# Will this change to a Trainium2 kernel pass its check?

The kernel runs 3 model parts in a row (wan, longf, mobilellm) on the 8 cores of one Trainium2 chip. It is written with Tile and Bass and kept as a source tree under src/, which a build step joins into one file. The check builds it, runs it in the instruction-level simulator with the race detector on, and compares the outputs with a reference. The source before the change passes.

## The change

~~~diff
--- a/src/common/rows.py
+++ b/src/common/rows.py
@@ -2,7 +2,9 @@
 OWN = 80
 def turn_rows(kit, s, dsts, src, banks, ready):
     pe = s.pe
-    for j, dst in enumerate(dsts):
+    for j in range(len(ready)):
+        dst, at = (dsts[j], 0) if len(dsts) > 1 else (dsts[0], 3 * j)
+        out = dst[:, at:at + 3, :]
         p = kit.bank16(banks[j])[:, 0:3 * OWN]
         pe.after(s.dve, ready[j])
         for f in range(3):
@@ -10,7 +12,7 @@
         line = s.act if j % 2 else s.dve
         line.after(pe, pe.did(last))
         view = p.rearrange("p (a b) -> p a b", a=3)
-        line.did(line.engine.activation(dst[:], view, ACT.Copy) if line is s.act else line.engine.tensor_copy(dst[:], view))
+        line.did(line.engine.activation(out, view, ACT.Copy) if line is s.act else line.engine.tensor_copy(out, view))
         s.finish(line, dst, kit.ps[banks[j] // 2])
 def wide_block(src, at, rows=128):
     return src[0:rows, at:at + 128]
--- a/src/longf/rows.py
+++ b/src/longf/rows.py
@@ -110,7 +110,7 @@
         rsqrt(s, st[:, 19:20], st[:, 18:19], "eps6", 1.0 / 1152)
         dve.after(act)
         ready = [dve.did(nc.vector.tensor_scalar(out=sb["m_y"][:, cut], in0=sb["y1"][:, cut], scalar1=st[:, 19:20], scalar2=None, op0=ALU.mult)) for cut in (slice(0, 384), slice(384, 768))]
-        turn_rows(kit, s, [sb["m_ys0"], sb["m_ys1"]], sb["m_y"], (2, 3), ready)
+        turn_rows(kit, s, [sb["m_ys"]], sb["m_y"], (2, 3), ready)
         s.finish(dve, sb["y1"], sb["l_z"], sb["l_x1"], sb["l_gm"], sb["l_bm"], sb["l_stat"], sb["m_y"], kit.ps[0])
         s.finish(act, sb["l_sq"], sb["eps5"], sb["eps6"], sb["y1"])
         s.finish(pe, sb["l_hid"], sb["ident"], sb["ones_sq"], sb["l_brow"], sb["m_y"], sb["heat"], kit.ps[2])
--- a/src/mobilellm/attention.py
+++ b/src/mobilellm/attention.py
@@ -22,10 +22,11 @@
     nc, sb = kit.nc, kit.sb
     with section(kit, "mobilellm projections") as s:
         pe, dve, act = s.pe, s.dve, s.act
-        warm(kit, s, 7, 28)
+        warm(kit, s, 7, 24)
+        copied = []
         for f in range(6):
-            dve.did(nc.vector.tensor_copy(sb["m_xt"][:, f, :, :], token_major(sb[f"m_yt{f // 3}"][:])[:, f % 3, :, :]))
-        pe.after(dve)
+            line, dst, src = (dve, act)[f % 2], sb["m_xt"][:, f, :, :], token_major(sb["m_yt"][:])[:, f, :, :]
+            copied.append((line, line.did(nc.scalar.activation(dst, src, ACT.Copy) if line is act else nc.vector.tensor_copy(dst, src))))
         x = sb["m_xt"][:].rearrange("p f r u -> p f (r u)")
         free, ends = {}, []
         turns = (("m_qa", 0, 128), ("m_k", 256, 128), ("m_qb", 128, 64))
@@ -41,6 +42,8 @@
                 pe.after(dve, free[i - 2])
             at = C.FIRST + 128 * i
             for k in range(C.KT):
+                if i == 0 and k < 6:
+                    pe.after(*copied[k])
                 last = nc.tensor.matmul(p, lhsT=x[:, k % 6, at:at + 128], rhs=sb["m_wqkv"][:, k, :], start=k == 0, stop=k == C.KT - 1)
             act.after(pe, pe.did(last))
             n = act.did(nc.scalar.activation(sb["m_v"][:, i, :], p[:, 256:320], ACT.Copy))
@@ -59,8 +62,8 @@
             else:
                 dve.did(nc.vector.tensor_scalar(out=sb[name][:], in0=src, scalar1=C.SCALE, scalar2=None, op0=ALU.mult))
             s.finish(line, sb[name], kit.ps[(4 + j) // 2])
-        s.finish(dve, sb["m_ra"], sb["m_rb"], sb["m_rot"], sb["m_cos2"], sb["m_sin2"], sb["m_yt0"], sb["m_yt1"], sb["m_xt"], kit.ps[0])
-        s.finish(act, sb["m_v"], kit.ps[0])
+        s.finish(dve, sb["m_ra"], sb["m_rb"], sb["m_rot"], sb["m_cos2"], sb["m_sin2"], sb["m_yt"], sb["m_xt"], kit.ps[0])
+        s.finish(act, sb["m_v"], kit.ps[0], sb["m_yt"], sb["m_xt"])
         s.finish(pe, sb["m_xt"], sb["m_wqkv"], sb["m_rot"], sb["ident"], sb["heat"], kit.ps[3])
 def unit(kit, n):
     sb, (i, h) = kit.sb, divmod(n, 3)
--- a/src/mobilellm/config.py
+++ b/src/mobilellm/config.py
@@ -9,15 +9,15 @@
     ("m_wqkv", [128, KT, 320], BF, "l_up", "m_qkv"), ("m_wffn", [128, KT, 768], BF, "l_out", "m_up"),
     ("m_cos", [128, 4, 32], BF, "l_o", "l_up"), ("m_sin", [128, 4, 32], BF, "l_o", "l_up"),
     ("m_cos2", [128, 4, 64], BF, "l_up", "m_qkv"), ("m_sin2", [128, 4, 64], BF, "l_up", "m_qkv"),
-    ("m_y", [OWN, 768], BF, "l_down", "l_down"), *((f"m_ys{j}", [128, 3, OWN], BF, "l_down", "m_in") for j in range(2)), *((f"m_yt{j}", [128, 8, 3, OWN], BF, "l_down", "m_qkv") for j in range(2)),
+    ("m_y", [OWN, 768], BF, "l_down", "l_down"), ("m_ys", [128, 6, OWN], BF, "l_down", "m_in"), ("m_yt", [128, 8, 6, OWN], BF, "l_down", "m_qkv"),
     ("m_xt", [128, 6, 8, OWN], BF, "m_qkv", "m_qkv"),
     ("m_ra", [128, 2, 256], BF, "m_qkv", "m_qkv"), ("m_rb", [128, 2, 256], BF, "m_qkv", "m_qkv"), ("m_rot", [128, 4, 6, 64], BF, "m_qkv", "m_qkv"),
     ("m_qa", [128, T], BF, "m_qkv", "m_attn"), ("m_qb", [64, T], BF, "m_qkv", "m_attn"), ("m_k", [128, T], BF, "m_qkv", "m_attn"),
     ("m_v", [128, 4, 64], BF, "m_qkv", "m_attn"),
     ("m_mix", [128, 2, 640], BF, "l_up", "m_o"), ("m_mix_all", [128, 16 * OWN + 48], BF, "m_attn", "m_o"),
-    ("m_x1", [OWN, D], F32, "m_o", "m_out"), ("m_sq", [OWN, D], BF, "m_o", "m_o"), ("m_h", [OWN, D], BF, "m_o", "m_o"), *((f"m_hs{j}", [128, 3, OWN], BF, "m_o", "m_up") for j in range(3)),
-    *((f"m_ht{j}", [128, 8, 3, OWN], BF, "m_o", "m_up") for j in range(3)), ("m_sg", [128, 3, T], BF, "m_up", "m_up"), ("m_hid", [128, 3, T], BF, "m_up", "m_down"),
-    *((f"m_part{j}", [128, 3, 640], BF, "m_down", "m_out") for j in range(3)), *((f"m_part_all{j}", [128, 24 * OWN + 48], BF, "m_down", "m_out") for j in range(3)),
+    ("m_x1", [OWN, D], F32, "m_o", "m_out"), ("m_sq", [OWN, D], BF, "m_o", "m_o"), ("m_h", [OWN, D], BF, "m_o", "m_o"), ("m_hs", [128, KT, OWN], BF, "m_o", "m_up"),
+    ("m_ht", [128, 8, KT, OWN], BF, "m_o", "m_up"), ("m_sg", [128, 3, T], BF, "m_up", "m_up"), ("m_hid", [128, 3, T], BF, "m_up", "m_down"),
+    *((f"m_part{j}", [128, 8, 3, OWN], BF, "m_down", "m_out") for j in range(3)), *((f"m_part_all{j}", [128, 24 * OWN + 48], BF, "m_down", "m_out") for j in range(3)),
     *((f"y2_{c}", [OWN, 384], BF, "m_out", "m_out") for c in range(3)), *((f"y2_all{c}", [OWN, 8, 384], BF, "m_out", "m_out") for c in range(3)),
 ]
 def loads(kit):
--- a/src/mobilellm/enter.py
+++ b/src/mobilellm/enter.py
@@ -16,7 +16,7 @@
         s.finish(s.dve, sb["m_cos"], sb["m_sin"], sb["m_cos2"], sb["m_sin2"], sb["m_mix"])
 def spread(kit):
     flat = lambda x, dims: x[:].rearrange(f"{dims} f u -> {dims} (f u)")
-    gather(kit, [(flat(kit.sb[f"m_yt{j}"], "p r"), flat(kit.sb[f"m_ys{j}"], "p")) for j in range(2)], "R p f -> S p R f")
+    gather(kit, [(flat(kit.sb["m_yt"], "p r"), flat(kit.sb["m_ys"], "p"))], "R p f -> S p R f")
 def fold_attention(kit):
     sb = kit.sb
     with section(kit, "mobilellm gain a") as s:
--- a/src/mobilellm/rows.py
+++ b/src/mobilellm/rows.py
@@ -36,18 +36,18 @@
         rsqrt(s, st[:, 4:5], st[:, 3:4], "eps6", 1.0 / C.D)
         dve.after(act)
         ready = [dve.did(nc.vector.tensor_scalar(out=sb["m_h"][:, cut(c)], in0=sb["m_x1"][:, cut(c)], scalar1=st[:, 4:5], scalar2=None, op0=ALU.mult)) for c in range(3)]
-        turn_rows(kit, s, [sb[f"m_hs{j}"] for j in range(3)], sb["m_h"], (3, 4, 5), ready)
+        turn_rows(kit, s, [sb["m_hs"]], sb["m_h"], (3, 4, 5), ready)
         s.finish(dve, sb["m_x1"], sb["y1"], sb["l_stat"], sb["m_h"], kit.ps[0], kit.ps[1])
         s.finish(act, sb["m_sq"], sb["m_x1"], sb["eps6"])
         s.finish(pe, sb["m_mix_all"], sb["m_h"], sb["ident"], sb["heat"], kit.ps[3])
     flat = lambda x, dims: x[:].rearrange(f"{dims} f u -> {dims} (f u)")
-    gather(kit, [(flat(sb[f"m_ht{j}"], "p r"), flat(sb[f"m_hs{j}"], "p")) for j in range(3)], "R p f -> S p R f")
+    gather(kit, [(flat(sb["m_ht"], "p r"), flat(sb["m_hs"], "p"))], "R p f -> S p R f")
 def up(kit):
     nc, sb = kit.nc, kit.sb
     with section(kit, "mobilellm up") as s:
         pe, dve, act = s.pe, s.dve, s.act
         freed = {}
-        warm(kit, s, 4, 24)
+        warm(kit, s, 4, 20)
         for m in range(3):
             banks = [kit.bank(2 * (m % 2) + a) for a in range(2)]
             if m >= 2:
@@ -55,8 +55,8 @@
             for a in range(2):
                 for lo, hi in ((0, 32), (32, 512)):
                     for k in range(C.KT):
-                        w, x = sb["m_wffn"][:, k, 384 * a + 128 * m:384 * a + 128 * m + 128], sb[f"m_ht{k // 3}"]
-                        rhs = x[:, 1, k % 3, 48:80] if hi == 32 else x[:, 2:8, k % 3, :]
+                        w, x = sb["m_wffn"][:, k, 384 * a + 128 * m:384 * a + 128 * m + 128], sb["m_ht"]
+                        rhs = x[:, 1, k, 48:80] if hi == 32 else x[:, 2:8, k, :]
                         last = nc.tensor.matmul(banks[a][:, lo:hi], lhsT=w, rhs=rhs, start=k == 0, stop=k == C.KT - 1)
                 n = pe.did(last)
                 if a == 0:
@@ -66,12 +66,12 @@
             dve.after(act)
             freed[m] = dve.did(nc.vector.tensor_tensor(out=sb["m_hid"][:, m, :], in0=banks[1], in1=sb["m_sg"][:, m, :], op=ALU.mult))
         s.finish(dve, sb["m_hid"], sb["m_sg"], kit.ps[0], kit.ps[1])
-        s.finish(pe, sb["heat"], kit.ps[2], sb["ident"], sb["m_wffn"], *(sb[f"m_ht{j}"] for j in range(3)))
+        s.finish(pe, sb["heat"], kit.ps[2], sb["ident"], sb["m_wffn"], sb["m_ht"])
 def down(kit):
     nc, sb = kit.nc, kit.sb
     with section(kit, "mobilellm down") as s:
         pe, dve, act = s.pe, s.dve, s.act
-        zeroed = {j: s.pool.did(nc.gpsimd.memset(sb[f"m_part{j}"][:, :, 0:C.FIRST], 0.0)) for j in range(3)}
+        zeroed = {j: s.pool.did(nc.gpsimd.memset(sb[f"m_part{j}"][:, 0:2, :, :], 0.0)) for j in range(3)}
         for j in range(3):
             pad(s, s.pool, sb[f"m_part_all{j}"])
         w = [s.weights(f"m_down{i}") for i in range(2)]
@@ -82,9 +82,11 @@
                 pe.after(*freed[m - 4])
             for k in range(3):
                 last = nc.tensor.matmul(p, lhsT=w[k // 2][:, k % 2, 128 * m:128 * m + 128], rhs=sb["m_hid"][:, k, :], start=k == 0, stop=k == 2)
-            line, out = (act, dve)[m % 2], sb[f"m_part{m // 3}"][:, m % 3, C.FIRST:]
+            line, out = (act, dve)[m % 2], sb[f"m_part{m // 3}"][:, :, m % 3, :]
             line.after(pe, pe.did(last))
-            freed[m] = (line, line.did(nc.scalar.activation(out, p, ACT.Copy) if line is act else nc.vector.tensor_copy(out, p)))
+            line.after(s.pool, zeroed[m // 3])
+            for dst, src in ((out[:, 1, 48:80], p[:, 0:32]), (out[:, 2:8, :], p[:, 32:512].rearrange("p (r u) -> p r u", u=OWN))):
+                freed[m] = (line, line.did(nc.scalar.activation(dst, src, ACT.Copy) if line is act else nc.vector.tensor_copy(dst, src)))
             s.finish(line, sb[f"m_part{m // 3}"], n=freed[m][1])
         for j in range(3):
             s.finish(s.pool, sb[f"m_part{j}"], n=zeroed[j])
@@ -93,8 +95,8 @@
         s.finish(act, kit.ps[2], kit.ps[3])
         s.finish(dve, kit.ps[2], kit.ps[3])
         s.finish(pe, sb["m_hid"])
-    dst = [sb[f"m_part_all{j}"][:, 0:24 * OWN].rearrange("p (r m u) -> p r m u", r=8, u=OWN) for j in range(3)]
-    scatter(kit, [(dst[j], sb[f"m_part{j}"][:]) for j in range(3)], "R p m (S u) -> S p R m u")
+    dst = [sb[f"m_part_all{j}"][:, 0:24 * OWN].rearrange("p (r f) -> p r f", r=8) for j in range(3)]
+    scatter(kit, [(dst[j], sb[f"m_part{j}"][:].rearrange("p s m u -> p s (m u)")) for j in range(3)], "R p S f -> S p R f")
 def total(kit):
     nc, sb = kit.nc, kit.sb
     with section(kit, "mobilellm total") as s:
--- a/src/schedule.py
+++ b/src/schedule.py
@@ -37,19 +37,19 @@
     nc = kit.nc
     consts.build(kit)
     begin(kit)
-    mod.first(kit)
+    norm.measure(kit)
     small_loads(kit)
-    nc.scalar.preload_act_table_set(EXP_SET)
     norm.run(kit)
     norm.rope_tables(kit)
     qkv.queries(kit)
     qkv.keys(kit)
     qkv.values(kit)
+    mod.second(kit)
     qkv.turned_keys(kit)
     qkv.turned_queries(kit)
     late_loads(kit)
+    mod.spread(kit)
     w_attention.run(kit)
-    mod.spread(kit)
     output.run(kit)
     query.run(kit)
     cross.run(kit)
--- a/src/wan/config.py
+++ b/src/wan/config.py
@@ -18,8 +18,8 @@
     ("cond_row", [1, 384], BF, "w_mod", "w_mod"), ("cond", [128, 3], BF, "w_mod", "w_attn"),
     ("vec_rows", [90, 128], BF, "w_mod", "w_mod"), ("vecs", [128, 90], F32, "w_mod", "w_up"),
     ("mod_a", [128, 12], F32, "w_mod", "w_mod"), ("mod_a_row", [12, 128], F32, "w_mod", "w_ln"), ("mod_a_rows", [12, 8, 128], F32, "w_mod", "w_ln"),
-    ("mod_b", [128, 24], F32, "w_qkv", "w_qkv"), ("mod_b_row", [24, 128], F32, "w_qkv", "w_attn"), ("mod_b_rows", [24, 8, 128], F32, "w_qkv", "w_mix"),
-    ("gate_rows", [12, 2, 128], BF, "w_mix", "w_o"),
+    ("mod_b", [128, 24], F32, "w_qkv", "w_qkv"), ("mod_b_row", [24, 128], F32, "w_qkv", "w_attn"), ("mod_b_rows", [24, 8, 128], F32, "w_qkv", "w_attn"),
+    ("gate_rows", [12, 2, 128], BF, "w_qkv", "w_attn"),
     ("mod", [128, 72], F32, "w_mod", "w_co"),
     ("mem", [128, D], BF, "w_mod", "w_qkv"), ("mem_t", [128, KT, 128], BF, "w_qkv", "w_qkv"),
     ("mk", [128, G], BF, "w_qkv", "w_qkv"), ("memkv", [128, 6, 128], BF, "w_qkv", "w_attn"),
@@ -41,7 +41,7 @@
     ("prob", [128, 3, 1024], BF, "w_attn", "m_attn"), ("prob_t", [128, 3, 1024], BF, "w_attn", "m_attn"),
     ("diag", [128, 3, 128], BF, "w_attn", "m_attn"), ("att_stat", [128, 16], F32, "w_attn", "m_attn"),
     *((f"mix{h}", [128, 8, 64], BF, "w_attn", "w_mix") for h in range(3)), *((f"mix_all{h}", [128, 8, 64], BF, "w_attn", "w_o") for h in range(3)),
-    ("x_own", [128, D], BF, "w_qkv", "w_o"), ("gate2", [128, D], BF, "w_mix", "w_o"), ("gate5", [128, D], BF, "w_mix", "w_down"),
+    ("x_own", [128, D], BF, "w_qkv", "w_o"), ("gate2", [128, D], BF, "w_attn", "w_o"), ("gate5", [128, D], BF, "w_attn", "w_down"),
     ("x1", [128, D], F32, "w_o", "w_co"), ("x1_b", [128, D], BF, "w_o", "w_o"), *((f"x1_t{c}", [128, 4, 128], BF, "w_o", "w_cq") for c in range(3)),
     ("q2", [128, D], BF, "w_cq", "w_cq"), *((f"q2_t{c}", [128, 4, 128], BF, "w_cq", "w_cross") for c in range(3)), ("cq", [128, 4], F32, "w_cq", "w_cross"),
     ("p2", [128, H, 256], BF, "w_cross", "w_cross"), ("p2_t", [128, 2 * H, 128], BF, "w_cross", "w_cross"),
--- a/src/wan/mod.py
+++ b/src/wan/mod.py
@@ -34,27 +34,29 @@
             out = psum[:, n * t:n * t + n]
             last = kit.nc.tensor.matmul(out, lhsT=rows[:, 2 * g + t, :], rhs=kit.sb["ident_f"][0:n, 0:n], start=g == 0, stop=g == 3)
     return s.pe.did(last)
-def first(kit):
-    nc, sb = kit.nc, kit.sb
-    with section(kit, "wan modulation a") as s:
-        pe, dve, act = s.pe, s.dve, s.act
-        cond, vecs = kit.bank(7)[:, 0:3], kit.bank16(6)[:, 0:90]
-        for k in range(3):
-            last = nc.tensor.matmul(cond[:, k:k + 1], lhsT=sb["cond_row"][0:1, k * 128:k * 128 + 128], rhs=sb["ones_sq"][0:1, 0:1], start=True, stop=True)
-        act.after(pe, pe.did(last))
-        act.did(nc.scalar.activation(sb["cond"][:], cond, ACT.Silu))
-        pe.did(nc.tensor.transpose(vecs, sb["vec_rows"][:, :], sb["ident"][0:90, 0:90]))
-        dve.after(pe)
-        dve.did(nc.vector.tensor_copy(sb["vecs"][:], vecs))
-        s.finish(dve, sb["vecs"])
-        pe.after(act)
-        cols, rows = kit.bank(5)[:, 0:12], kit.bank(4)[0:12, 0:128]
-        partial(kit, s, ["w_mod_a0", "w_mod_a1"], 2, 12, cols)
-        rows_out(kit, s, sb["mod_a"][:], cols, sb["mod_a_row"][:], rows)
-        s.finish(dve, sb["mod_a"], sb["mod_a_row"], kit.ps[3], kit.ps[2])
-        s.finish(pe, sb["cond_row"], sb["vec_rows"], sb["cond"], sb["ident"], sb["ident_f"], sb["ones_sq"])
-        s.finish(act, kit.ps[3])
-    gather(kit, [(sb["mod_a_rows"][:], sb["mod_a_row"][:])], "R p f -> S p R f")
+def vectors(kit, s):
+    nc, sb, (pe, dve, act) = kit.nc, kit.sb, (s.pe, s.dve, s.act)
+    cond, vecs = kit.bank(7)[:, 0:3], kit.bank16(6)[:, 0:90]
+    for k in range(3):
+        last = nc.tensor.matmul(cond[:, k:k + 1], lhsT=sb["cond_row"][0:1, k * 128:k * 128 + 128], rhs=sb["ones_sq"][0:1, 0:1], start=True, stop=True)
+    act.after(pe, pe.did(last))
+    act.did(nc.scalar.activation(sb["cond"][:], cond, ACT.Silu))
+    s.finish(act, kit.ps[3])
+    pe.did(nc.tensor.transpose(vecs, sb["vec_rows"][:, :], sb["ident"][0:90, 0:90]))
+    dve.after(pe)
+    dve.did(nc.vector.tensor_copy(sb["vecs"][:], vecs))
+    s.finish(dve, sb["vecs"], kit.ps[3])
+    pe.after(act)
+    s.finish(pe, sb["cond_row"], sb["vec_rows"], sb["ident"], sb["ones_sq"])
+def first(kit, s):
+    sb = kit.sb
+    cols, rows = kit.bank(5)[:, 0:12], kit.bank(4)[0:12, 0:128]
+    partial(kit, s, ["w_mod_a0", "w_mod_a1"], 2, 12, cols)
+    rows_out(kit, s, sb["mod_a"][:], cols, sb["mod_a_row"][:], rows)
+    s.finish(s.dve, sb["mod_a"], sb["mod_a_row"], kit.ps[2])
+    s.finish(s.pe, sb["cond"], sb["ident_f"])
+def spread_first(kit):
+    gather(kit, [(kit.sb["mod_a_rows"][:], kit.sb["mod_a_row"][:])], "R p f -> S p R f")
 def apply_first(kit, s, psum):
     nc, sb = kit.nc, kit.sb
     add_up(kit, s, sb["mod_a_rows"], psum)
--- a/src/wan/norm.py
+++ b/src/wan/norm.py
@@ -1,9 +1,8 @@
-from src.common.base import ACT, ALU
+from src.common.base import ACT, ALU, EXP_SET
 from src.common.lines import section
 from src.common.norms import moments, normalize, rsqrt, stats
 from src.common.warm import warm
-from src.wan import config as C
-from src.wan.mod import apply_first
+from src.wan import config as C, mod
 from src.wan.tokens import half
 def load(kit, s, piece, engine, pid):
     x = kit.sb[f"x_half{piece}"]
@@ -11,76 +10,79 @@
 def load_rope(kit, s, engine, pid):
     for name in ("cos", "sin"):
         s.load("load_d", kit.sb[name], half(kit.sb[name], kit.ins[f"wan_{name}"], pid % 2, 0, 4), engine)
-def run(kit):
+def tile(kit, i):
+    return kit.sb[f"x_half{i // 2}"][:, i % 2, :]
+def measure(kit):
     nc, sb = kit.nc, kit.sb
-    with section(kit, "wan first norm") as s:
-        pe, dve, act = s.pe, s.dve, s.act
+    with section(kit, "wan modulation a, norm") as s:
+        act, dve = s.act, s.dve
         st = [sb["ln_stat"][:, 21 * i:21 * i + 21] for i in range(C.TILES)]
-        normal, turned, emptied = {}, {}, {}
-        tile = lambda i: sb[f"x_half{i // 2}"][:, i % 2, :]
-        def measure(i):
+        ends = {}
+        def look(i):
             for c in range(3):
-                stats(s, tile(i), st[i], c, 3)
+                stats(s, tile(kit, i), st[i], c, 3)
             moments(s, st[i], 3)
             act.after(dve)
             rsqrt(s, st[i][:, 20:21], st[i][:, 19:20], "eps6")
-        def divide(i, n):
-            dve.after(act, n)
-            normal[i] = normalize(s, tile(i), tile(i), st[i][:, 18:19], st[i][:, 20:21])
+            ends[i] = act.n
+        def divide(i):
+            dve.after(act, ends[i])
+            normalize(s, tile(kit, i), tile(kit, i), st[i][:, 18:19], st[i][:, 20:21])
+        mod.vectors(kit, s)
+        nc.scalar.preload_act_table_set(EXP_SET)
+        warm(kit, s, 2, 8)
+        look(0)
+        look(1)
+        divide(0)
+        divide(1)
+        s.finish(dve, sb["x_half0"])
+        mod.first(kit, s)
+        look(2)
+        look(3)
+        divide(2)
+        divide(3)
+        s.finish(dve, sb["x_half1"])
+        s.finish(act, sb["ln_stat"], sb["eps6"])
+        s.finish(s.pe, sb["heat"], kit.ps[1])
+    mod.spread_first(kit)
+def run(kit):
+    nc, sb = kit.nc, kit.sb
+    with section(kit, "wan norm turned") as s:
+        pe, dve, act = s.pe, s.dve, s.act
+        turned, emptied = {}, {}
         def turn(b, k):
             j = 12 * b + k
             p = kit.bank16(j % 4)[:, 0:256]
             if j >= 4:
                 pe.after(*emptied[j - 4])
             for a in range(2):
-                i = 2 * b + a
-                last = nc.tensor.transpose(p[:, a * 128:(a + 1) * 128], tile(i)[:, k * 128:(k + 1) * 128], sb["ident"][:])
+                last = nc.tensor.transpose(p[:, a * 128:(a + 1) * 128], tile(kit, 2 * b + a)[:, k * 128:(k + 1) * 128], sb["ident"][:])
             turned[j] = pe.did(last)
         def modulate(b, k):
             j = 12 * b + k
             p, out = kit.bank16(j % 4)[:, 0:256], sb[f"h_t{b}"][:, k, :]
             scale, shift = sb["mod"][:, 12 + k:13 + k], sb["mod"][:, k:k + 1]
-            line = (act, dve)[k % 2]
+            line = act if k % 3 == 0 else dve
             line.after(pe, turned[j])
             if line is dve:
                 n = dve.did(nc.vector.tensor_scalar(out=out, in0=p, scalar1=scale, scalar2=shift, op0=ALU.mult, op1=ALU.add))
             else:
                 n = act.did(nc.scalar.activation(out, p, ACT.Identity, scale=scale, bias=shift))
             emptied[j] = (line, n)
-            if k >= C.KT - 2:
+            if k >= C.KT - 3:
                 s.finish(line, sb[f"h_t{b}"])
-        measure(0)
-        a0 = act.n
-        measure(1)
-        divide(0, a0)
-        divide(1, act.n)
         warm(kit, s, 4, 8)
-        ready = apply_first(kit, s, kit.bank(7)[:, 0:24])
+        ready = mod.apply_first(kit, s, kit.bank(7)[:, 0:24])
         act.after(dve, ready)
-        pe.after(dve, normal[1])
-        for k in range(4):
+        for k in range(3):
             turn(0, k)
-        measure(2)
-        a2 = act.n
-        for k in range(C.KT):
-            modulate(0, k)
-            if k + 4 < C.KT:
-                turn(0, k + 4)
-            if k == 5:
-                measure(3)
-                a3 = act.n
-        divide(2, a2)
-        divide(3, a3)
-        pe.after(dve, normal[3])
-        for k in range(C.KT):
-            turn(1, k)
-            if k >= 3:
-                modulate(1, k - 3)
-        for k in range(C.KT - 3, C.KT):
-            modulate(1, k)
+        for j in range(24):
+            modulate(j // 12, j % 12)
+            if j + 3 < 24:
+                turn((j + 3) // 12, (j + 3) % 12)
         s.finish(pe, sb["x_half0"], sb["x_half1"], sb["ident"], sb["ident_f"], sb["mod_a_rows"], sb["heat"], kit.ps[2])
         s.finish(dve, sb["mod"], sb["vecs"], kit.ps[0], kit.ps[1], kit.ps[3])
-        s.finish(act, sb["ln_stat"], sb["eps6"], kit.ps[1], kit.ps[0])
+        s.finish(act, kit.ps[1], kit.ps[0])
 def rope_tables(kit):
     nc, sb = kit.nc, kit.sb
     with section(kit, "wan rotary tables") as s:
--- a/src/wan/qkv.py
+++ b/src/wan/qkv.py
@@ -2,7 +2,7 @@
 from src.common.exchange import gather, swap
 from src.common.lines import section
 from src.common.norms import rsqrt
-from src.wan import config as C, memkv, mod
+from src.wan import config as C, memkv
 from src.wan.bias import bias_row
 QUERIES, KEYS = 0, 1
 def project(kit, s, name, i, psum):
@@ -118,6 +118,5 @@
         s.finish(s.act, sb["memkv"], kit.ps[3])
         s.finish(s.dve, sb["diag8"], sb["diag_m"], sb["rstd"])
         s.finish(s.pe, sb["rot"], sb["mk"], sb["ident"])
-    mod.second(kit)
     memkv.share(kit)
 
~~~

## Review

The change moves the Wan modulation and norm sections, merges the m_ys, m_yt, m_hs and m_ht tiles, and shifts tile lifetimes. Which files make up src, so that placement and sections can be opened?

~~~text
$ wc -l src/*
     1 src/NAME
   206 src/build.py
    53 src/common/arena.py
   119 src/common/attend.py
    27 src/common/base.py
    27 src/common/consts.py
    45 src/common/exchange.py
    73 src/common/lines.py
    15 src/common/norms.py
    21 src/common/rows.py
    54 src/common/stream.py
     3 src/common/warm.py
    59 src/longf/attention.py
    37 src/longf/config.py
    46 src/longf/enter.py
   118 src/longf/rows.py
     7 src/main.py
    88 src/mobilellm/attention.py
    46 src/mobilellm/config.py
    37 src/mobilellm/enter.py
   119 src/mobilellm/rows.py
   116 src/schedule.py
    26 src/wan/attention.py
    19 src/wan/bias.py
    77 src/wan/config.py
   102 src/wan/cross.py
    47 src/wan/cross_output.py
    89 src/wan/ffn.py
    48 src/wan/memkv.py
    94 src/wan/mod.py
    90 src/wan/norm.py
    27 src/wan/output.py
   122 src/wan/qkv.py
    31 src/wan/query.py
    25 src/wan/tokens.py
    37 src/wan/wide.py
  2151 total
~~~

The listing shows 36 files, 34 of them besides NAME and build.py, with src/common/arena.py and lines.py as the likely homes of placement and waits. How does src/common/lines.py define section, after, did, finish and load?

~~~text
$ cat -n src/common/lines.py | sed -n '1,73p'
1	from contextlib import contextmanager
2	class Line:
3	    def __init__(self, engine, sem):
4	        self.engine, self.sem, self.n = engine, sem, 0
5	    def did(self, inst, by=1):
6	        inst.then_inc(self.sem, by)
7	        self.n += by
8	        return self.n
9	    def after(self, line, n=None):
10	        self.engine.wait_ge(line.sem, line.n if n is None else n)
11	class Section:
12	    def __init__(self, kit):
13	        nc, sem = kit.nc, kit.sems
14	        self.kit, self.done, self.loaded, self.read, self.groups = kit, {}, {}, {}, {}
15	        self.pe, self.dve, self.act = Line(nc.tensor, sem["pe"]), Line(nc.vector, sem["dve"]), Line(nc.scalar, sem["act"])
16	        self.pool, self.sp = Line(nc.gpsimd, sem["pool"]), Line(nc.sync, sem["sp"])
17	    def finish(self, line, *tensors, n=None):
18	        self.done.setdefault((line.sem, line.n if n is None else n), []).extend(t[:] for t in tensors)
19	    def load(self, group, tensor, parts, engine=None):
20	        engine = engine or self.kit.nc.sync
21	        sem = self.kit.sems[group]
22	        entry = self.groups.setdefault(group, [sem, 0, []])
23	        for dst, src in parts:
24	            engine.dma_start(out=dst, in_=src).then_inc(sem, 16)
25	            entry[1] += 16
26	        entry[2].append(tensor)
27	    def weights(self, name, line=None):
28	        stream = self.kit.stream
29	        slot = stream.slot(name)
30	        if slot in self.loaded:
31	            (line or self.pe).engine.wait_ge(stream.sems[slot], self.loaded[slot])
32	        return stream.get(name)
33	    def drop(self, name, line=None, n=None, hold=False):
34	        stream, line = self.kit.stream, line or self.pe
35	        self.read[stream.slot(name)] = (line, line.n if n is None else n)
36	        stream.release(name)
37	        if not hold:
38	            self.refill()
39	    def refill(self, line=None, n=None):
40	        stream = self.kit.stream
41	        if line:
42	            self.sp.after(line, n)
43	        while (slot := stream.free()) is not None:
44	            if slot in self.read:
45	                self.sp.after(*self.read[slot])
46	            self.loaded[slot] = stream.issue(self.loaded.get(slot, 0))
47	    def prefetch(self, count):
48	        stream = self.kit.stream
49	        for _ in range(count):
50	            slot = stream.free()
51	            self.loaded[slot] = stream.issue()
52	    def keep(self, *names):
53	        stream = self.kit.stream
54	        for name in names:
55	            self.read[stream.slot(name)] = (self.pe, self.pe.n)
56	    def close(self):
57	        stream = self.kit.stream
58	        for slot, (line, n) in self.read.items():
59	            if slot not in self.loaded:
60	                self.finish(line, stream.slots[slot], n=n)
61	        for line in (self.pe, self.dve, self.act, self.pool, self.sp):
62	            if line.n:
63	                self.done.setdefault((line.sem, line.n), [])
64	        for sem, n, tensors in self.groups.values():
65	            self.done.setdefault((sem, n), []).extend(t[:] for t in tensors)
66	        for slot, n in self.loaded.items():
67	            self.done.setdefault((stream.sems[slot], n), []).append(stream.slots[slot][:])
68	@contextmanager
69	def section(kit, name):
70	    s = Section(kit)
71	    with kit.tc.tile_critical(name=name, done=s.done):
72	        yield s
73	        s.close()
~~~

The listing names src/common/arena.py with 53 lines, and the change alters several lifetimes in the config tables. How does src/common/arena.py place tiles by first and last stage, and what happens when two lifetimes meet?

~~~text
$ cat -n src/common/arena.py | sed -n '1,53p'
1	from src.common.base import BF, F32, U8, nbytes
2	ARENA_BYTES = 206 * 1024
3	RING_SLOTS, SLOT_BYTES = 18, 6144
4	PAD = 64
5	FAR = 5
6	def round_up(n):
7	    return (n + PAD - 1) // PAD * PAD
8	def plan(rows, stages, base):
9	    for far in range(FAR, 0, -1):
10	        out = place(rows, stages, base, far)
11	        if not isinstance(out, str):
12	            return out
13	    raise AssertionError(out)
14	def place(rows, stages, base, far):
15	    at = {s: i for i, s in enumerate(stages)}
16	    size_of = lambda r: round_up(nbytes(r[1], r[2]))
17	    life = lambda r: at[r[4]] - at[r[3]] + 1
18	    todo = sorted(rows, key=lambda r: (life(r) < len(stages), -life(r) * size_of(r), r[0]))
19	    placed, out = [], {}
20	    for name, shape, dtype, first, last in todo:
21	        lo, hi, size = at[first], at[last], round_up(nbytes(shape, dtype))
22	        assert lo <= hi and name not in out, name
23	        best = None
24	        for offset in sorted({0, *(o + s for o, s, _, _ in placed), *(o - size for o, _, _, _ in placed)}):
25	            if offset < 0 or offset + size > base:
26	                continue
27	            gap = far
28	            for o, s, a, b in placed:
29	                if o < offset + size and offset < o + s:
30	                    gap = min(gap, a - hi if a > hi else lo - b)
31	            if gap > 0 and (best is None or gap > best[0]):
32	                best = (gap, offset)
33	        if not best:
34	            return f"{name}: no {size} bytes at {first}..{last}"
35	        placed.append((best[1], size, lo, hi))
36	        out[name] = (best[1], shape, dtype)
37	    return out
38	class Arena:
39	    def __init__(self, ctx, nc, rows, stages):
40	        region = ctx.enter_context(nc.sbuf_tensor("arena", [128, ARENA_BYTES], U8))
41	        base = nc.lookup_mloc(region).addr
42	        self.ring = [
43	            nc.alloc_sbuf_tensor_at(f"ring{i}", [128, SLOT_BYTES // 2], BF, offset=base + i * SLOT_BYTES)
44	            for i in range(RING_SLOTS)
45	        ]
46	        above = base + RING_SLOTS * SLOT_BYTES
47	        self.of = {
48	            name: nc.alloc_sbuf_tensor_at(name, list(shape), dtype, offset=above + offset)
49	            for name, (offset, shape, dtype) in plan(rows, stages, ARENA_BYTES - RING_SLOTS * SLOT_BYTES).items()
50	        }
51	        self.ps = [ctx.enter_context(nc.psum_tensor(f"ps{i}", [128, 1024], F32)) for i in range(4)]
52	    def __getitem__(self, name):
53	        return self.of[name]
~~~

Section.done keys tensors by semaphore and count, the waits of lines.py use wait_ge on per-engine semaphores or, for weights, on those of the stream slots, and the arena places by stage lifetimes. How do load, partial, rows_out, first and second in src/wan/mod.py wait and write?

~~~text
$ cat -n src/wan/mod.py | sed -n '1,80p'
1	from src.common.base import ACT, ALU, BF
2	from src.common.exchange import gather
3	from src.common.lines import section
4	from src.wan import config as C
5	def load(kit, s):
6	    sb, ins, act = kit.sb, kit.ins, kit.nc.scalar
7	    s.load("load_a", sb["cond_row"], [(sb["cond_row"][:], ins["wan_cond"][:, :])], act)
8	    rows, blocks = sb["vec_rows"], lambda x: x.rearrange("(a b) -> a b", b=128)
9	    s.load("load_a", rows, [
10	        (rows[0:72, :], blocks(ins["wan_b_mod"][:])), (rows[72:89, :], blocks(ins["wan_b_up"][0:2176])),
11	        (rows[89:90, :], blocks(ins["wan_b_up"][2112:2240])),
12	    ], act)
13	def partial(kit, s, names, per, blocks, psum):
14	    views = [s.weights(n) for n in names]
15	    for b in range(blocks):
16	        for k in range(3):
17	            w = views[k // per][:, k % per, b * 128:b * 128 + 128]
18	            last = kit.nc.tensor.matmul(psum[:, b:b + 1], lhsT=w, rhs=kit.sb["cond"][:, k:k + 1], start=k == 0, stop=k == 2)
19	    s.pe.did(last)
20	    for n in names:
21	        s.drop(n)
22	def rows_out(kit, s, cols, psum, rows, psum_out):
23	    nc = kit.nc
24	    s.dve.after(s.pe)
25	    s.dve.did(nc.vector.tensor_copy(cols, psum))
26	    s.pe.after(s.dve)
27	    s.pe.did(nc.tensor.transpose(psum_out, cols, kit.sb["ident_f"][:]))
28	    s.dve.after(s.pe)
29	    s.dve.did(nc.vector.tensor_copy(rows, psum_out))
30	def add_up(kit, s, rows, psum):
31	    n = rows.shape[0]
32	    for t in range(2):
33	        for g in range(4):
34	            out = psum[:, n * t:n * t + n]
35	            last = kit.nc.tensor.matmul(out, lhsT=rows[:, 2 * g + t, :], rhs=kit.sb["ident_f"][0:n, 0:n], start=g == 0, stop=g == 3)
36	    return s.pe.did(last)
37	def first(kit):
38	    nc, sb = kit.nc, kit.sb
39	    with section(kit, "wan modulation a") as s:
40	        pe, dve, act = s.pe, s.dve, s.act
41	        cond, vecs = kit.bank(7)[:, 0:3], kit.bank16(6)[:, 0:90]
42	        for k in range(3):
43	            last = nc.tensor.matmul(cond[:, k:k + 1], lhsT=sb["cond_row"][0:1, k * 128:k * 128 + 128], rhs=sb["ones_sq"][0:1, 0:1], start=True, stop=True)
44	        act.after(pe, pe.did(last))
45	        act.did(nc.scalar.activation(sb["cond"][:], cond, ACT.Silu))
46	        pe.did(nc.tensor.transpose(vecs, sb["vec_rows"][:, :], sb["ident"][0:90, 0:90]))
47	        dve.after(pe)
48	        dve.did(nc.vector.tensor_copy(sb["vecs"][:], vecs))
49	        s.finish(dve, sb["vecs"])
50	        pe.after(act)
51	        cols, rows = kit.bank(5)[:, 0:12], kit.bank(4)[0:12, 0:128]
52	        partial(kit, s, ["w_mod_a0", "w_mod_a1"], 2, 12, cols)
53	        rows_out(kit, s, sb["mod_a"][:], cols, sb["mod_a_row"][:], rows)
54	        s.finish(dve, sb["mod_a"], sb["mod_a_row"], kit.ps[3], kit.ps[2])
55	        s.finish(pe, sb["cond_row"], sb["vec_rows"], sb["cond"], sb["ident"], sb["ident_f"], sb["ones_sq"])
56	        s.finish(act, kit.ps[3])
57	    gather(kit, [(sb["mod_a_rows"][:], sb["mod_a_row"][:])], "R p f -> S p R f")
58	def apply_first(kit, s, psum):
59	    nc, sb = kit.nc, kit.sb
60	    add_up(kit, s, sb["mod_a_rows"], psum)
61	    s.dve.after(s.pe)
62	    s.dve.did(nc.vector.tensor_tensor(out=sb["mod"][:, 0:24], in0=psum, in1=sb["vecs"][:, 0:24], op=ALU.add))
63	    s.dve.after(s.dve)
64	    return s.dve.did(nc.vector.tensor_scalar(out=sb["mod"][:, 12:24], in0=sb["mod"][:, 12:24], scalar1=1.0, scalar2=None, op0=ALU.add))
65	def second(kit):
66	    nc, sb = kit.nc, kit.sb
67	    with section(kit, "wan modulation b") as s:
68	        cols, rows = kit.bank(7)[:, 0:24], kit.bank(6)[0:24, 0:128]
69	        partial(kit, s, ["w_mod_b0", "w_mod_b1", "w_mod_b2"], 1, 24, cols)
70	        rows_out(kit, s, sb["mod_b"][:], cols, sb["mod_b_row"][:], rows)
71	        s.finish(s.dve, sb["mod_b"], sb["mod_b_row"], kit.ps[3])
72	        s.finish(s.pe, sb["cond"], sb["ident_f"])
73	    gather(kit, [(sb["mod_b_rows"][:], sb["mod_b_row"][:])], "R p f -> S p R f")
74	def spread(kit):
75	    nc, sb = kit.nc, kit.sb
76	    with section(kit, "wan modulation spread") as s:
77	        pe, dve = s.pe, s.dve
78	        psum = kit.bank(7)[:, 0:48]
79	        add_up(kit, s, sb["mod_b_rows"], psum)
80	        dve.after(pe)
~~~

Section semaphores come from kit.sems, with counts restarting at zero in each Section object. Which stages and tile lifetimes does src/wan/config.py define around gate_rows, gate2, gate5 and mod_b_rows?

~~~text
$ cat -n src/wan/config.py | sed -n '1,77p'
1	from src.common.base import BF, F32, ds
2	from src.common.stream import Load, block
3	T, D, H, MEM = 1024, 1536, 12, 256
4	KT, HEADS, G, TILES = 12, 3, 384, 4
5	SCALE = 0.088388348
6	HID = 2240
7	HT = 18
8	UP_BLOCKS = [(c, min(512, HID - c)) for c in range(0, HID, 512)]
9	HALF = D // 2
10	GROUPED = ("core_a", "core_b")
11	SPEC = {
12	    "wan_w_mod": (GROUPED, None), "wan_cond": (None, GROUPED), "wan_mem": ("hbm", None), "wan_w_up": (None, "hbm"), "wan_b_up": ("hbm",), "wan_w_down": ("hbm", None),
13	    **{f"wan_w_{n}": (None, GROUPED) for n in ("q", "k", "v", "ck", "cv")},
14	    **{f"wan_{n}": (GROUPED,) for n in ("b_q", "b_k", "b_v", "b_ck", "b_cv", "g_qn", "g_kn", "g_ckn")},
15	}
16	STAGES = ["w_mod", "w_ln", "w_qkv", "w_attn", "w_mix", "w_o", "w_cq", "w_cross", "w_co", "w_up", "w_down", "w_out"]
17	BUFFERS = [
18	    ("cond_row", [1, 384], BF, "w_mod", "w_mod"), ("cond", [128, 3], BF, "w_mod", "w_attn"),
19	    ("vec_rows", [90, 128], BF, "w_mod", "w_mod"), ("vecs", [128, 90], F32, "w_mod", "w_up"),
20	    ("mod_a", [128, 12], F32, "w_mod", "w_mod"), ("mod_a_row", [12, 128], F32, "w_mod", "w_ln"), ("mod_a_rows", [12, 8, 128], F32, "w_mod", "w_ln"),
21	    ("mod_b", [128, 24], F32, "w_qkv", "w_qkv"), ("mod_b_row", [24, 128], F32, "w_qkv", "w_attn"), ("mod_b_rows", [24, 8, 128], F32, "w_qkv", "w_mix"),
22	    ("gate_rows", [12, 2, 128], BF, "w_mix", "w_o"),
23	    ("mod", [128, 72], F32, "w_mod", "w_co"),
24	    ("mem", [128, D], BF, "w_mod", "w_qkv"), ("mem_t", [128, KT, 128], BF, "w_qkv", "w_qkv"),
25	    ("mk", [128, G], BF, "w_qkv", "w_qkv"), ("memkv", [128, 6, 128], BF, "w_qkv", "w_attn"),
26	    ("memkv_all", [128, 8, 6, 128], BF, "w_qkv", "w_cross"),
27	    ("brow", [128, D], BF, "w_qkv", "w_down"), ("brow_g", [128, 768], BF, "w_mod", "w_qkv"),
28	    ("g_q", [128, G], BF, "w_mod", "w_qkv"), ("g_k", [128, G], BF, "w_mod", "w_qkv"), ("g_ck", [128, G], BF, "w_mod", "w_qkv"),
29	    ("g_cq", [128, D], BF, "w_qkv", "w_cq"),
30	    *((f"x_half{j}", [128, 2, D], BF, "w_mod", "w_ln") for j in range(2)), ("ln_stat", [128, 84], F32, "w_ln", "w_ln"), *((f"h_t{b}", [128, KT, 256], BF, "w_ln", "w_qkv") for b in range(2)),
31	    ("cos", [128, TILES, 64], BF, "w_mod", "w_ln"), ("sin", [128, TILES, 64], BF, "w_mod", "w_ln"),
32	    ("cos2", [128, TILES, 64, 2], BF, "w_ln", "w_qkv"), ("sin2", [128, TILES, 64, 2], BF, "w_ln", "w_qkv"),
33	    ("raw", [128, 2, G], BF, "w_qkv", "w_qkv"), ("rope_a", [128, 2, G], BF, "w_qkv", "w_qkv"), ("rope_b", [128, 2, G], BF, "w_qkv", "w_qkv"),
34	    ("rot", [128, 2, TILES, G], BF, "w_qkv", "w_qkv"), ("square", [128, 512], BF, "w_qkv", "w_cq"),
35	    ("ssq", [128, 9], F32, "w_qkv", "w_qkv"), ("sum_row", [9, 128], F32, "w_qkv", "w_qkv"), ("sum_rows", [72, 128], F32, "w_qkv", "w_qkv"),
36	    ("rstd", [128, 9], F32, "w_qkv", "w_qkv"), ("stat", [128, 64], F32, "w_cross", "w_co"),
37	    ("diag8", [128, 8, 128], BF, "w_qkv", "w_qkv"), ("diag4", [128, 4, 128], BF, "w_cross", "w_cross"), ("diag_m", [128, 128], BF, "w_qkv", "w_qkv"),
38	    ("k_own", [128, HEADS, 512], BF, "w_qkv", "w_attn"), ("k_oth", [128, HEADS, 512], BF, "w_qkv", "w_attn"),
39	    ("v_own", [128, TILES, G], BF, "w_qkv", "w_attn"), ("v_oth", [128, TILES, G], BF, "w_qkv", "w_attn"),
40	    ("q_t", [128, HEADS, 512], BF, "w_qkv", "w_attn"),
41	    ("prob", [128, 3, 1024], BF, "w_attn", "m_attn"), ("prob_t", [128, 3, 1024], BF, "w_attn", "m_attn"),
42	    ("diag", [128, 3, 128], BF, "w_attn", "m_attn"), ("att_stat", [128, 16], F32, "w_attn", "m_attn"),
43	    *((f"mix{h}", [128, 8, 64], BF, "w_attn", "w_mix") for h in range(3)), *((f"mix_all{h}", [128, 8, 64], BF, "w_attn", "w_o") for h in range(3)),
44	    ("x_own", [128, D], BF, "w_qkv", "w_o"), ("gate2", [128, D], BF, "w_mix", "w_o"), ("gate5", [128, D], BF, "w_mix", "w_down"),
45	    ("x1", [128, D], F32, "w_o", "w_co"), ("x1_b", [128, D], BF, "w_o", "w_o"), *((f"x1_t{c}", [128, 4, 128], BF, "w_o", "w_cq") for c in range(3)),
46	    ("q2", [128, D], BF, "w_cq", "w_cq"), *((f"q2_t{c}", [128, 4, 128], BF, "w_cq", "w_cross") for c in range(3)), ("cq", [128, 4], F32, "w_cq", "w_cross"),
47	    ("p2", [128, H, 256], BF, "w_cross", "w_cross"), ("p2_t", [128, 2 * H, 128], BF, "w_cross", "w_cross"),
48	    *((f"cmix{c}", [128, 4, 128], BF, "w_cross", "w_co") for c in range(3)), ("x2", [128, D], F32, "w_co", "w_down"),
49	    ("x2_h", [128, D], BF, "w_co", "w_co"), *((f"h2{o}{c}", [128, 4, 128], BF, "w_co", "w_up") for c in range(3) for o in ("", "_oth")),
50	    ("hid", [128, HT, 256], BF, "w_up", "w_down"), ("x2g", [128, HALF], F32, "w_down", "w_down"),
51	    *((f"part{i}{o}", [128, HALF], BF, "w_down", "w_down") for i in range(2) for o in ("", "_oth")),
52	    *((f"y0_{h}", [128, HALF], BF, "w_down", "l_o") for h in ("lo", "hi")),
53	]
54	def loads(kit):
55	    ins, out = kit.ins, []
56	    rows = lambda src, k, n: src[k * 128:(k + n) * 128].rearrange("(k p) c -> p k c", p=128)
57	    def grouped(name):
58	        w = ins[f"wan_w_{name}"]
59	        return [block(f"w_{name}{i}", rows(w, 6 * i, 6), (6, G)) for i in range(2)]
60	    w_a, w_b = (ins["wan_w_mod"][:, ds(kit.pid_sp % 2 * n + at, n)] for at, n in ((0, D), (3072, 2 * D)))
61	    first = [block(f"w_mod_a{k // 2}", rows(w_a, k, n), (n, D)) for k, n in ((0, 2), (2, 1))]
62	    rest = [block(f"w_mod_b{k}", rows(w_b, k, 1), (1, 2 * D)) for k in range(3)]
63	    out += first + grouped("q") + grouped("k") + grouped("ck") + grouped("v") + grouped("cv") + rest
64	    w_o = ins["wan_w_o"][:, :].rearrange("(g h p) c -> p g h c", h=3, p=128)
65	    out += [block(f"w_o{i}", w_o[:, i % 2 * 2:i % 2 * 2 + 2, i // 2, :], (2, D)) for i in range(6)]
66	    for name in ("cq", "co"):
67	        out += [block(f"w_{name}{i}", rows(ins[f"wan_w_{name}"], 2 * i, 2), (2, D)) for i in range(6)]
68	    for b, (c, n) in enumerate(UP_BLOCKS):
69	        out += [block(f"w_up{b}_{i}", rows(ins["wan_w_up"], 6 * i, 6)[:, :, c:c + n], (6, n)) for i in range(2)]
70	    w = ins["wan_w_down"]
71	    for half in range(2):
72	        cols = slice(half * HALF, (half + 1) * HALF)
73	        out += [block(f"w_down{half}_{i}", rows(w, 4 * i, 4)[:, :, cols], (4, HALF)) for i in range(4)]
74	        last = lambda view, cols=cols: [(view[:, 0, :], w[2048:2176, cols]), (view[64:128, 1, :], w[2176:2240, cols])]
75	        out.append(Load(f"w_down{half}_4", (2, HALF), last))
76	    assert all(isinstance(x, Load) for x in out)
77	    return out
~~~

Those lines showed ln_stat living from w_ln while measure now uses it with w_mod tiles. The diff splits the old run of src/wan/norm.py into measure and run, with a three-deep turn over four banks. Which waits did the old run hold between the norm, the transposes and the modulation?

~~~text
$ cat -n src/wan/norm.py | sed -n '1,80p'
1	from src.common.base import ACT, ALU
2	from src.common.lines import section
3	from src.common.norms import moments, normalize, rsqrt, stats
4	from src.common.warm import warm
5	from src.wan import config as C
6	from src.wan.mod import apply_first
7	from src.wan.tokens import half
8	def load(kit, s, piece, engine, pid):
9	    x = kit.sb[f"x_half{piece}"]
10	    s.load(f"load_x{piece}", x, half(x, kit.ins["wan_x"], pid % 2, 2 * piece, 2), engine)
11	def load_rope(kit, s, engine, pid):
12	    for name in ("cos", "sin"):
13	        s.load("load_d", kit.sb[name], half(kit.sb[name], kit.ins[f"wan_{name}"], pid % 2, 0, 4), engine)
14	def run(kit):
15	    nc, sb = kit.nc, kit.sb
16	    with section(kit, "wan first norm") as s:
17	        pe, dve, act = s.pe, s.dve, s.act
18	        st = [sb["ln_stat"][:, 21 * i:21 * i + 21] for i in range(C.TILES)]
19	        normal, turned, emptied = {}, {}, {}
20	        tile = lambda i: sb[f"x_half{i // 2}"][:, i % 2, :]
21	        def measure(i):
22	            for c in range(3):
23	                stats(s, tile(i), st[i], c, 3)
24	            moments(s, st[i], 3)
25	            act.after(dve)
26	            rsqrt(s, st[i][:, 20:21], st[i][:, 19:20], "eps6")
27	        def divide(i, n):
28	            dve.after(act, n)
29	            normal[i] = normalize(s, tile(i), tile(i), st[i][:, 18:19], st[i][:, 20:21])
30	        def turn(b, k):
31	            j = 12 * b + k
32	            p = kit.bank16(j % 4)[:, 0:256]
33	            if j >= 4:
34	                pe.after(*emptied[j - 4])
35	            for a in range(2):
36	                i = 2 * b + a
37	                last = nc.tensor.transpose(p[:, a * 128:(a + 1) * 128], tile(i)[:, k * 128:(k + 1) * 128], sb["ident"][:])
38	            turned[j] = pe.did(last)
39	        def modulate(b, k):
40	            j = 12 * b + k
41	            p, out = kit.bank16(j % 4)[:, 0:256], sb[f"h_t{b}"][:, k, :]
42	            scale, shift = sb["mod"][:, 12 + k:13 + k], sb["mod"][:, k:k + 1]
43	            line = (act, dve)[k % 2]
44	            line.after(pe, turned[j])
45	            if line is dve:
46	                n = dve.did(nc.vector.tensor_scalar(out=out, in0=p, scalar1=scale, scalar2=shift, op0=ALU.mult, op1=ALU.add))
47	            else:
48	                n = act.did(nc.scalar.activation(out, p, ACT.Identity, scale=scale, bias=shift))
49	            emptied[j] = (line, n)
50	            if k >= C.KT - 2:
51	                s.finish(line, sb[f"h_t{b}"])
52	        measure(0)
53	        a0 = act.n
54	        measure(1)
55	        divide(0, a0)
56	        divide(1, act.n)
57	        warm(kit, s, 4, 8)
58	        ready = apply_first(kit, s, kit.bank(7)[:, 0:24])
59	        act.after(dve, ready)
60	        pe.after(dve, normal[1])
61	        for k in range(4):
62	            turn(0, k)
63	        measure(2)
64	        a2 = act.n
65	        for k in range(C.KT):
66	            modulate(0, k)
67	            if k + 4 < C.KT:
68	                turn(0, k + 4)
69	            if k == 5:
70	                measure(3)
71	                a3 = act.n
72	        divide(2, a2)
73	        divide(3, a3)
74	        pe.after(dve, normal[3])
75	        for k in range(C.KT):
76	            turn(1, k)
77	            if k >= 3:
78	                modulate(1, k - 3)
79	        for k in range(C.KT - 3, C.KT):
80	            modulate(1, k)
~~~

The diff of src/mobilellm/attention.py replaces one pe.after(dve) by waits for each copied slice. Does any matrix multiply read m_xt before the first projection loop?

~~~text
$ cat -n src/mobilellm/attention.py | sed -n '1,66p'
1	from src.common.attend import Attend, Unit
2	from src.common.base import ACT, ALU
3	from src.common.exchange import scatter
4	from src.common.lines import section
5	from src.common.rows import OWN, pad, token_major
6	from src.common.warm import warm
7	from src.mobilellm import config as C
8	def rotate(kit, s, i, p, free):
9	    nc, sb, dve = kit.nc, kit.sb, s.dve
10	    heads = lambda x: x.rearrange("p (h e) -> p h e", h=4)
11	    x, a, b = heads(p[:, 0:256]), heads(sb["m_ra"][:, i % 2, :]), heads(sb["m_rb"][:, i % 2, :])
12	    dve.did(nc.vector.tensor_tensor(out=a, in0=x, in1=sb["m_cos2"][:, i, :].unsqueeze(1).to_broadcast([128, 4, 64]), op=ALU.mult))
13	    for half in range(2):
14	        to, frm = slice(32 * half, 32 * half + 32), slice(32 - 32 * half, 64 - 32 * half)
15	        sin = sb["m_sin2"][:, i, to].unsqueeze(1).to_broadcast([128, 4, 32])
16	        free[i] = dve.did(nc.vector.tensor_tensor(out=b[:, :, to], in0=x[:, :, frm], in1=sin, op=ALU.mult))
17	    dve.after(dve)
18	    rot, twice = sb["m_rot"][:, i, :, :], lambda v: v[:, 3:4, :].to_broadcast([128, 2, 64])
19	    dve.did(nc.vector.tensor_tensor(out=rot[:, 0:3, :], in0=a[:, 0:3, :], in1=b[:, 0:3, :], op=ALU.add))
20	    return dve.did(nc.vector.tensor_tensor(out=rot[:, 4:6, :], in0=twice(a), in1=twice(b), op=ALU.add))
21	def project(kit):
22	    nc, sb = kit.nc, kit.sb
23	    with section(kit, "mobilellm projections") as s:
24	        pe, dve, act = s.pe, s.dve, s.act
25	        warm(kit, s, 7, 28)
26	        for f in range(6):
27	            dve.did(nc.vector.tensor_copy(sb["m_xt"][:, f, :, :], token_major(sb[f"m_yt{f // 3}"][:])[:, f % 3, :, :]))
28	        pe.after(dve)
29	        x = sb["m_xt"][:].rearrange("p f r u -> p f (r u)")
30	        free, ends = {}, []
31	        turns = (("m_qa", 0, 128), ("m_k", 256, 128), ("m_qb", 128, 64))
32	        def turn(i):
33	            pe.after(dve, ends[i])
34	            flat = sb["m_rot"][:, i, :, :].rearrange("p h e -> p (h e)")
35	            for j, (name, lo, n) in enumerate(turns):
36	                last = nc.tensor.transpose(kit.bank16(4 + j)[0:n, 128 * i:128 * i + 128], flat[:, lo:lo + n], sb["ident"][:])
37	            return last
38	        for i in range(4):
39	            p = kit.bank(i % 2)[:, 0:320]
40	            if i >= 2:
41	                pe.after(dve, free[i - 2])
42	            at = C.FIRST + 128 * i
43	            for k in range(C.KT):
44	                last = nc.tensor.matmul(p, lhsT=x[:, k % 6, at:at + 128], rhs=sb["m_wqkv"][:, k, :], start=k == 0, stop=k == C.KT - 1)
45	            act.after(pe, pe.did(last))
46	            n = act.did(nc.scalar.activation(sb["m_v"][:, i, :], p[:, 256:320], ACT.Copy))
47	            dve.after(act, n)
48	            ends.append(rotate(kit, s, i, p, free))
49	            if i >= 2:
50	                turn(i - 2)
51	        turn(2)
52	        n = pe.did(turn(3))
53	        for j, (name, lo, width) in enumerate(turns):
54	            line = act if j == 1 else dve
55	            line.after(pe, n)
56	            src = kit.bank16(4 + j)[0:width, 0:512]
57	            if j == 1:
58	                act.did(nc.scalar.activation(sb[name][:], src, ACT.Copy))
59	            else:
60	                dve.did(nc.vector.tensor_scalar(out=sb[name][:], in0=src, scalar1=C.SCALE, scalar2=None, op0=ALU.mult))
61	            s.finish(line, sb[name], kit.ps[(4 + j) // 2])
62	        s.finish(dve, sb["m_ra"], sb["m_rb"], sb["m_rot"], sb["m_cos2"], sb["m_sin2"], sb["m_yt0"], sb["m_yt1"], sb["m_xt"], kit.ps[0])
63	        s.finish(act, sb["m_v"], kit.ps[0])
64	        s.finish(pe, sb["m_xt"], sb["m_wqkv"], sb["m_rot"], sb["ident"], sb["heat"], kit.ps[3])
65	def unit(kit, n):
66	    sb, (i, h) = kit.sb, divmod(n, 3)
~~~

The project section was printed as it was before the change: m_xt is first read by the matmul at line 44 of src/mobilellm/attention.py, after pe.after(dve) at line 28, which the diff replaces by waits for the copied slices. The lines of mod.py and norm.py showed apply_first returning as ready the DVE count of its last write, that of mod[:, 12:24], with act's the only wait that names it. In the old run measure(2) stood between; do stats and moments of norms.py hold a DVE wait on DVE?

~~~text
$ cat -n src/common/norms.py | sed -n '1,15p'
1	from src.common.base import ACT, ALU
2	def rsqrt(s, out, x, eps, scale=1.0):
3	    act = s.act
4	    act.did(act.engine.activation(out, x, ACT.Ln, bias=s.kit.sb[eps][0:x.shape[0], :], scale=scale))
5	    act.after(act)
6	    return act.did(act.engine.activation(out, out, ACT.Exp, scale=-0.5))
7	def stats(s, x, st, c, chunks):
8	    n = x.shape[1] // chunks
9	    return s.dve.did(s.dve.engine.bn_stats(out=st[:, 6 * c:6 * c + 6], in_=x[:, c * n:(c + 1) * n]))
10	def moments(s, st, chunks):
11	    s.dve.after(s.dve)
12	    end = 6 * chunks
13	    return s.dve.did(s.dve.engine.bn_aggr(out=st[:, end:end + 2], in_=st[:, 0:end].rearrange("p (c s) -> p c s", s=6)))
14	def normalize(s, out, x, mean, rstd):
15	    return s.dve.did(s.dve.engine.tensor_scalar(out=out, in0=x, scalar1=mean, scalar2=rstd, op0=ALU.subtract, op1=ALU.mult))
~~~

moments line 11 of norms.py waits for DVE on DVE, so measure(2) covered ready in the old run. The section body in run now goes from the DVE write of mod[:, 12:24] to DVE reads of columns 13 and 14 with a PE wait alone. Which lines under docs rule on consecutive dependent instructions of one engine without a semaphore?

~~~text
$ grep -rnE '[Ss]ame[- ]engine|same engine|back-to-back|read-after-write|RAW\b|race detector' docs
(library or docs, not printed)
~~~

The changed run reads mod[:, 13] on DVE after a wait for PE turned[1] alone, with ready unwaited on DVE. The doc search pointed to engines/02-vector-engine.md line 325. What does it say of a scalar operand written by the preceding DVE instruction?

~~~text
$ cat -n docs/trainium-docs/engines/02-vector-engine.md | sed -n '312,332p'
(library or docs, not printed)
~~~

Line 325 of the vector page, from measurements on trn2 in the default relaxed mode and without a semaphore, reports stale values when a tensor_reduce statistic serves the DVE op right after it as scalar operand; a semaphore, a DVE op in between or forced strict ordering each cured that. The doc search also pointed to 01-bass.md line 203; what does it require between dependent instructions of one engine?

~~~text
$ cat -n docs/trainium-docs/programming-models/01-bass.md | sed -n '192,222p'
(library or docs, not printed)
~~~

In the diff, warm stands before apply_first. Does bank or warm under src/common hide a wait?

~~~text
$ grep -rnE 'def (bank|bank16|warm)|return .*ps\[|matmul\(kit|heat|EXP_SET|self\.turn' src/common
src/common/warm.py:1:def warm(kit, s, bank, count):
src/common/warm.py:3:        kit.nc.tensor.matmul(kit.bank(bank), lhsT=kit.sb["ident"][:], rhs=kit.sb["heat"][:], start=True, stop=True)
src/common/base.py:9:EXP_SET = "natural_log_exp_and_others"
src/common/base.py:19:        self.sb, self.stream, self.turn = None, None, 0
src/common/base.py:20:    def bank(self, b):
src/common/base.py:21:        return self.ps[b // 2][:, (b % 2) * 512:(b % 2) * 512 + 512]
src/common/base.py:23:        return self.ps[p][:, :]
src/common/base.py:24:    def bank16(self, b):
src/common/consts.py:6:    ("eps6", [128, 1], F32), ("eps5", [128, 1], F32), ("pick", [72, 9], F32), ("heat", [128, 512], BF), ("lower", [128, 128], BF), ("upper", [128, 128], BF),
src/common/consts.py:20:        fills = (("heat", 0.5), ("ident", 1.0), ("ident_f", 1.0), ("lower", 0.0), ("upper", 0.0), ("ones_sq", 1.0), ("eps6", 1e-6), ("eps5", 1e-5))
src/common/consts.py:26:        for name in ("ones_sq", "heat", "eps6", "eps5"):
src/common/attend.py:8:    def __init__(self, kit, s, units, wide, out_bank, heat=()):
src/common/attend.py:9:        self.kit, self.s, self.units, self.wide, self.out_bank, self.heat = kit, s, units, wide, out_bank, heat
src/common/attend.py:10:        self.scored, self.topped, self.exped, self.ready, self.turned, self.emptied, self.mixed = ({} for _ in range(7))
src/common/attend.py:45:            act.after(self.s.pe, self.turned[n - 3])
src/common/attend.py:56:            dve.after(self.s.pe, self.turned[n - 3])
src/common/attend.py:68:        t, prob, ends = self.turned_at(n), self.prob(n), {}
src/common/attend.py:73:        ends[u.width] = self.turned[n] = ends.get(u.width) or pe.did(last)
src/common/attend.py:103:            if n < len(self.heat):
src/common/attend.py:104:                warm(self.kit, self.s, *self.heat[n])
src/common/attend.py:112:                self.turn(n - 2)
src/common/attend.py:119:        s.finish(s.pe, kit.sb["prob"], kit.sb["ident"], kit.sb["prob_t"], kit.sb["heat"], *read)
~~~

The last lines gave bank mapping and warm as bare matmuls; the detector's same-engine rule was not shown, though 02-vector-engine.md line 325 reports stale reads in the cases it measured and 01-bass.md line 203 says that an engine often needs a wait on itself. Arena fit, broadcast limits and the edges of attention stay open. Does the check report a race at the first DVE modulation?

## Verdict

1. The change splits the norm: measure takes statistics and divisions, run keeps apply_first, transposes and modulation; spread moves ahead; row tiles merge.
2. Before, apply_first (mod.py line 64) wrote mod[:, 12:24] on DVE as ready; act waited for it (norm.py line 59). On DVE, measure(2) followed, and moments (norms.py line 11) waits for DVE on itself, which covered ready before modulate(0, 1).
3. Now nothing stands between. modulate(0, 1) on DVE waits for PE turned[1] alone. In run's code, turn(0, 0) to turn(0, 2) wait for no DVE count, since turn waits for an entry of emptied only from j = 4 on. It reads mod[:, 13] as scale, unordered with line 64; modulate(0, 2) does likewise with column 14. This should fire.
4. ln_stat in measure: tiles of w_mod alone may share its bytes. cond_row and vec_rows are read before DVE's wait for PE in vectors; mod_a is read before rows_out's wait. Closed for those reads.
5. PSUM in run: turn(j) waits for emptied[j - 4], set earlier. Closed.
6. m_xt: PE waits for each copied slice before the first matmul that reads it (attention.py line 44 before the change). Closed.
7. m_part: both writers wait for zeroed. Closed.
8. Arena fit with gate2 and gate5 at w_attn, and broadcast limits, are open, weighed as likely harmless.
9. The risk that weighs most is step 3: likely a data race.

Forecast: data race.

## The check

~~~text
tile_stack_wan_longf_mobilellm.py: 34 modules, 1990 lines
E   concourse.bass_interp.WorkerRaceCondition: Worker process crashed during simulation: 1 (exit code 1), 2 (exit code 1), 3 (exit code 1), 4 (exit code 1), 5 (exit code 1), 6 (exit code 1), 7 (exit code 1), 8 (exit code 1)
E   Worker 1 raised bass_rust.RaceCondition: Single-core race (core 0)
E   READ(timed_kernel/mod_198) without proper synchronization with prior op WRITE(timed_kernel/mod_198) which is DVE instruction #33, but this READ is only synchronized with DVE instructions through #32.
E   Prior Instruction I-552 : DVE TensorScalarPtr wait:S[dve]>=32 out=[dt.float32@timed_kernel/mod_198_set+12:[[72, 128], [1, 12]]] in=[dt.float32@timed_kernel/mod_198_set+12:[[72, 128], [1, 12]], 1] op0=AluOpType.add reverse0=False op1=AluOpType.bypass reverse1=False apply_transpose=False is_tensor_scalar_addr=False is_scalar_tensor_tensor=False is_tensor_tensor_scan=False negate_second_output=False  update:S[dve]++1 layer=timed_kernel
E   Current Instruction I-565 : DVE TensorScalarPtr wait:S[pe]>=7 out=[dt.bfloat16@timed_kernel/h_t0_141_set+256:[[3072, 128], [1, 256]]] in=[dt.bfloat16@ps0_set+1024:[[2048, 128], [1, 256]], dt.float32@timed_kernel/mod_198_set+13:[[72, 128], [1, 1]], dt.float32@timed_kernel/mod_198_set+1:[[72, 128], [1, 1]]] op0=AluOpType.mult reverse0=False op1=AluOpType.add reverse1=False apply_transpose=False is_tensor_scalar_addr=False is_scalar_tensor_tensor=False is_tensor_tensor_scan=False negate_second_output=False  update:S[dve]++1 layer=timed_kernel
E   Prior WRITE AP: PhysicalAccessPattern(ap=[[72, 128], [1, 12]], offset=12, dtype=dt.float32, dynamic_ap_info=None, memref='timed_kernel/mod_198', memsetref='timed_kernel/mod_198_set', shape_register=None, bass_ap=None)
E   Current READ AP: PhysicalAccessPattern(ap=[[72, 128], [1, 1]], offset=13, dtype=dt.float32, dynamic_ap_info=None, memref='timed_kernel/mod_198', memsetref='timed_kernel/mod_198_set', shape_register=None, bass_ap=None)
E   Shadow view of prior WRITE:214
E   Shadow view of current READ:226
E   Prior Instruction Traceback:
E     File "test_sim_stack_wan_longf_mobilellm.py", line 1161, in test_tile_stack_wan_longf_mobilellm
E       _rtest()
E     File "test_sim_stack_wan_longf_mobilellm.py", line 867, in test_tile_stack_wan_longf_mobilellm
E       _ret = tile_stack_wan_longf_mobilellm_kernel(tc, ins, outs)
E     File "src/main.py:7, in tile_stack_wan_longf_mobilellm_kernel
E       schedule__run(tc, ins, outs)
E     File "src/schedule.py:114, in schedule__run
E       schedule__wan_layer(kit)
E     File "src/schedule.py:42, in schedule__wan_layer
E       wan_norm__run(kit)
E     File "src/wan/norm.py:75, in wan_norm__run
E       ready = wan_mod__apply_first(kit, s, kit.bank(7)[:, 0:24])
E     File "src/wan/mod.py:66, in wan_mod__apply_first
E       return s.dve.did(nc.vector.tensor_scalar(out=sb["mod"][:, 12:24], in0=sb["mod"][:, 12:24], scalar1=1.0, scalar2=None, op0=common_base__ALU.add))
E   Current Instruction Traceback:
E     File "test_sim_stack_wan_longf_mobilellm.py", line 1161, in test_tile_stack_wan_longf_mobilellm
E       _rtest()
E     File "test_sim_stack_wan_longf_mobilellm.py", line 867, in test_tile_stack_wan_longf_mobilellm
E       _ret = tile_stack_wan_longf_mobilellm_kernel(tc, ins, outs)
E     File "src/main.py:7, in tile_stack_wan_longf_mobilellm_kernel
E       schedule__run(tc, ins, outs)
E     File "src/schedule.py:114, in schedule__run
E       schedule__wan_layer(kit)
E     File "src/schedule.py:42, in schedule__wan_layer
E       wan_norm__run(kit)
E     File "src/wan/norm.py:80, in wan_norm__run
E       modulate(j // 12, j % 12)
E     File "src/wan/norm.py:68, in modulate
E       n = dve.did(nc.vector.tensor_scalar(out=out, in0=p, scalar1=scale, scalar2=shift, op0=common_base__ALU.mult, op1=common_base__ALU.add))
E   caused by RuntimeError: in instruction I-565: OpDebugInfo(OpDebugInfoData { op_name: None, tensorizer_id: None, filename: Some("tile_stack_wan_longf_mobilellm.py"), lineno: Some(1610), bass_funcname: Some("wan_norm__run.<locals>.modulate"), kernel_name: Some("test_tile_stack_wan_longf_mobilellm:timed_kernel"), 
E   (The other workers' errors are in this exception's `raised`, and on stderr.)
1 failed
~~~

## Finding the cause

The check stopped on DVE reading mod offset 13 in modulate, synchronized through DVE 32, after the write that is DVE 33, as forecast. Which lines now surround ready in run of the changed src/wan/norm.py, and is the act wait line unique there?

~~~text
$ cat -n src/wan/norm.py | sed -n '47,86p'
47	    mod.spread_first(kit)
48	def run(kit):
49	    nc, sb = kit.nc, kit.sb
50	    with section(kit, "wan norm turned") as s:
51	        pe, dve, act = s.pe, s.dve, s.act
52	        turned, emptied = {}, {}
53	        def turn(b, k):
54	            j = 12 * b + k
55	            p = kit.bank16(j % 4)[:, 0:256]
56	            if j >= 4:
57	                pe.after(*emptied[j - 4])
58	            for a in range(2):
59	                last = nc.tensor.transpose(p[:, a * 128:(a + 1) * 128], tile(kit, 2 * b + a)[:, k * 128:(k + 1) * 128], sb["ident"][:])
60	            turned[j] = pe.did(last)
61	        def modulate(b, k):
62	            j = 12 * b + k
63	            p, out = kit.bank16(j % 4)[:, 0:256], sb[f"h_t{b}"][:, k, :]
64	            scale, shift = sb["mod"][:, 12 + k:13 + k], sb["mod"][:, k:k + 1]
65	            line = act if k % 3 == 0 else dve
66	            line.after(pe, turned[j])
67	            if line is dve:
68	                n = dve.did(nc.vector.tensor_scalar(out=out, in0=p, scalar1=scale, scalar2=shift, op0=ALU.mult, op1=ALU.add))
69	            else:
70	                n = act.did(nc.scalar.activation(out, p, ACT.Identity, scale=scale, bias=shift))
71	            emptied[j] = (line, n)
72	            if k >= C.KT - 3:
73	                s.finish(line, sb[f"h_t{b}"])
74	        warm(kit, s, 4, 8)
75	        ready = mod.apply_first(kit, s, kit.bank(7)[:, 0:24])
76	        act.after(dve, ready)
77	        for k in range(3):
78	            turn(0, k)
79	        for j in range(24):
80	            modulate(j // 12, j % 12)
81	            if j + 3 < 24:
82	                turn((j + 3) // 12, (j + 3) % 12)
83	        s.finish(pe, sb["x_half0"], sb["x_half1"], sb["ident"], sb["ident_f"], sb["mod_a_rows"], sb["heat"], kit.ps[2])
84	        s.finish(dve, sb["mod"], sb["vecs"], kit.ps[0], kit.ps[1], kit.ps[3])
85	        s.finish(act, kit.ps[1], kit.ps[0])
86	def rope_tables(kit):
~~~

Line 76 is the wait of act for ready and occurs once in run; DVE has no wait for ready before its first modulation at line 68. Does the check pass once DVE also waits for ready there, or does it name another hazard?

The race detector names instruction I-565, the DVE tensor_scalar of modulate (src/wan/norm.py line 68), reading mod at offset 13, against I-552, the DVE write of mod[:, 12:24] at src/wan/mod.py line 66, which is DVE instruction 33; the read is synchronized with DVE through 32. I-565 waits for PE 7 alone, turned[1] of line 60, and the code of turn has no DVE wait while j is below 4. Line 76 makes act wait for ready, and DVE has no such wait. The change set this off by moving the statistics out of run into measure: in the old run measure(2) stood between ready and the first DVE modulation, and moments (src/common/norms.py line 11) makes DVE wait for its own count.

~~~diff
--- a/src/wan/norm.py
+++ b/src/wan/norm.py
@@ -74,6 +74,7 @@
         warm(kit, s, 4, 8)
         ready = mod.apply_first(kit, s, kit.bank(7)[:, 0:24])
         act.after(dve, ready)
+        dve.after(dve, ready)
         for k in range(3):
             turn(0, k)
         for j in range(24):
~~~

The race on mod in run should be cured, because every DVE modulation then follows a DVE wait for ready. The kernel likely passes; of the points left open, the arena's placement already gave no complaint in the build that reached the simulator.

~~~text
tile_stack_wan_longf_mobilellm.py: 34 modules, 1991 lines
Relative error of output 0 in the simulator: 2.558e-03
Relative error of output 1 in the simulator: 4.765e-03
Relative error of output 2 in the simulator: 6.048e-03
1 passed
~~~

## Why

The change moves the statistics from run in src/wan/norm.py into measure. In the old run, measure(2) stood between apply_first and the first modulation; its moments (src/common/norms.py line 11) made DVE wait on its own semaphore at a count that included ready. In the changed run, modulate(0, 1) on DVE waits for PE alone, on a transpose that follows no wait for ready. The detector raised RaceCondition: the read of tile mod at offset 13 was synchronized with DVE through 32, while the write of mod[:, 12:24] was DVE 33. Adding dve.after(dve, ready) alone made the check pass, which isolates the cause.

In these versions of run, DVE's first scale read of mod held where a DVE wait covering ready came first, inside moments or written out, and failed where none did.

Read before the verdict: src/common/lines.py:1-73, src/common/arena.py:1-53, src/wan/mod.py:1-80, src/wan/config.py:1-77, src/wan/norm.py:1-80, src/mobilellm/attention.py:1-66, src/common/norms.py:1-15, docs/trainium-docs/engines/02-vector-engine.md:312-332, docs/trainium-docs/programming-models/01-bass.md:192-222.
